# Will this change to a Trainium2 kernel pass its check?

The kernel runs 3 model parts in a row (starcoder3, gmlpb, pe) on the 8 cores of one Trainium2 chip. It is written with Tile and Bass and kept as a source tree under src/, which a build step joins into one file. The check builds it, runs it in the instruction-level simulator with the race detector on, and compares the outputs with a reference. The source before the change passes.

## The change

~~~diff
--- a/src/gmlp/order.py
+++ b/src/gmlp/order.py
@@ -20,7 +20,7 @@
             plan.load_win1(s, (2,), s.m["sv"])
         else:
             eplan.load(s, ("w_q",), s.m["sv"])
-        fill(s, 3)
+        fill(s, 4 if b else 3)
         gate.mix(s, b, big)
         if b == 0:
             plan.load_win1(s, (3,), s.m["gate"])
--- a/src/pe/order.py
+++ b/src/pe/order.py
@@ -6,41 +6,44 @@
     B = s.banks.ring
     consts.build_late(s)
     qkv.tables(s, B(1, 2))
-    fill(s, 4)
+    fill(s, 3)
     enter.own_columns(s, s.pid["pool"])
     plan.store_y1(s)
     enter.normalise(s, [B(i) for i in (1, 2, 3, 4)])
     down.pull(s)
+    down.send(s, 3)
+    down.send(s, 4)
     big, small = B(1, 2), B(3, 4)
-    for n in ("w_k", "w_q", "w_v"):
+    sr, tr, mr = B(6, 7), B(3, 4), B(5)
+    for n in ("w_k", "w_q"):
         qkv.evacuate(s, n, qkv.block(s, n, big), big, small)
-    qkv.turn_v(s, small)
-    down.send(s, 3)
-    sr, tr, mr = B(1, 2), B(3, 4), B(5)
+    v = qkv.block(s, "w_v", big)
     for u in range(9):
         if u < 6:
             attend.scores(s, u, sr)
             attend.soften(s, u, sr)
+        if u == 1:
+            qkv.evacuate(s, "w_v", v, big, small)
+            qkv.turn_v(s, small)
         if u in (5, 8):
             attend.product(s, (u - 5) // 3, mr)
         if 2 <= u < 8:
             attend.turn(s, u - 2, tr)
-        if u in (1, 2, 4, 5, 6):
+        if u in (1, 2):
             fill(s, 1)
     attend.send(s)
     fill(s, 99)
     s.m["down_over"] = [(s.pe, s.pe.n)]
     down.own_pulled(s)
     down.send_rows(s, 1)
+    down.own(s, 3, 0, 80, B(0), s.act)
+    down.own(s, 4, 0, 80, B(0), s.act)
     for t in range(3):
         out.tile(s, t, B(1, 2))
     out.send_stats(s)
-    down.send(s, 4)
-    down.own(s, 3, 0, 80, B(0), s.act)
+    down.send_rows(s, 2)
     out.normalise(s, B(3))
     down.send(s, 5, after=s.m["eh2"])
-    down.own(s, 4, 0, 80, B(0), s.act)
-    down.send_rows(s, 2)
     mlp.up(s, B(1, 2, 3))
     out.send_residual(s)
     mlp.down(s, B(4, 5, 6, 7))
--- a/src/pe/plan.py
+++ b/src/pe/plan.py
@@ -12,14 +12,14 @@
     s.ehT, s.eh2, s.ex2s = a.take("ehT", [128, 8, T]), a.take("eh2", [128, 8, T]), a.take("ex2s", [48, 8, 128])
     s.eq, s.ek, s.evT = (a.take(n, [128, T]) for n in ("eq", "ek", "evT"))
     s.ev = a.take("ev", [128, TILES, 128])
-    s.exn = Ring([a.take(f"exn{i}", [128, 512]) for i in range(2)])
+    s.exn = Ring([a.take(f"exn{i}", [128, 512]) for i in range(3)])
     s.epT = Ring([a.take(f"epT{i}", [128, TILES, T]) for i in range(2)])
     s.e_soft = softmax.rings(a, "esm", T)
     s.emix, s.ehown = a.take("emix", [128, T]), a.take("ehown", [128, T])
     s.ex2, s.exown = a.take("ex2", [128, TILES, 128]), a.take("exown", [128, TILES, 128])
     s.ehid = a.take("ehid", [128, 4, T])
     s.ehn = Ring([a.take(f"ehn{i}", [128, 128]) for i in range(2)])
-    s.ejunk = a.take("ejunk", [128, 128])
+    s.ejunk = region(s, "F", 24 * 1024 + 1792).take("ejunk", [128, 128])
     s.epart, s.egot, s.y2 = b.take("epart", [128, TILES, D]), b.take("egot", [128, 8, D]), b.take("y2", [48, D])
     s.elm = region(s, "E", 28672).take("elm", [48, D])
     s.ebo = region(s, "F", 24 * 1024 + 1536).take("ebo", [1, 128])
--- a/src/star/order.py
+++ b/src/star/order.py
@@ -91,7 +91,7 @@
     for t in range(5):
         for third, _ in enumerate(out.tile(s, t, wo)):
             next(s.attention, None)
-            if t in (2, 3) and third == 1:
+            if t in (2, 3) and third == 0:
                 norm2.turn(s, t - 2, s.flip_ring)
         norm2.send_stats(s, t)
         if t:
@@ -115,7 +115,7 @@
     s.down_ring = B(5, 6, 7, 0)
     for m in range(6):
         up.block(s, 1, m, ring)
-        if m == 2:
+        if m == 4:
             for t in range(2):
                 down.partial(s, 0, t, s.down_ring, (s.dve, s.act)[t % 2])
             down.send(s, 0, 0, 2)
@@ -128,6 +128,7 @@
     s.bulk = iter([(0, 4)] + [(j, t) for j in range(1, 6) for t in range(5)])
     fill(s, 1)
     down.send(s, 0, 4, 1)
+    fill(s, 2)
     down.own(s, 0, 0, 64, s.down_ring, s.act)
 def fill(s, n):
     for _ in range(n):
~~~

## Review

The diff adds fill(s, 2) before down.own in src/star/order.py and moves down.partial and down.send to m == 4 and norm2.turn to third == 0. Which sends, fills and rings surround those hunks in that file, and what does fill take from s.bulk?

~~~text
$ cat -n src/star/order.py | sed -n '80,150p'
80	        if u >= 3 and u % 3 == 2:
81	            attend.product(s, (u - 5) // 3 + 0, s.mix_ring)
82	            attend.send(s, (u - 5) // 3)
83	        if 2 <= u < 17:
84	            attend.turn(s, u - 2, s.flip_ring)
85	        yield
86	def back(s):
87	    B = s.banks.ring
88	    wo = B(0, 1)
89	    for _ in range(5):
90	        next(s.attention)
91	    for t in range(5):
92	        for third, _ in enumerate(out.tile(s, t, wo)):
93	            next(s.attention, None)
94	            if t in (2, 3) and third == 1:
95	                norm2.turn(s, t - 2, s.flip_ring)
96	        norm2.send_stats(s, t)
97	        if t:
98	            norm2.normalise(s, t - 1)
99	    s.m["mixall_read"] = [(s.pe, s.pe.n)]
100	    attention_over = [(s.pe, s.pe.n), (s.dve, s.dve.n), (s.act, s.act.n), (s.pool, s.pool.n), *s.m["mix_read"]]
101	    ring = B(2, 3, 4)
102	    up.block(s, 0, 0, ring)
103	    norm2.turn(s, 2, s.flip_ring)
104	    norm2.normalise(s, 4)
105	    up.block(s, 0, 1, ring)
106	    norm2.turn(s, 3, s.flip_ring)
107	    up.block(s, 0, 2, ring)
108	    norm2.turn(s, 4, s.flip_ring)
109	    down.send_residual(s)
110	    for m in range(3, 6):
111	        up.block(s, 0, m, ring)
112	    down.load(s, [s.m["h2", 4], *s.m["mixall_read"], *(s.m["acc", 1, j] for j in range(3)), s.m["vT", 1], s.m["kv_read", 1]])
113	    gplan.load_first(s, attention_over)
114	    down.add_bias(s)
115	    s.down_ring = B(5, 6, 7, 0)
116	    for m in range(6):
117	        up.block(s, 1, m, ring)
118	        if m == 2:
119	            for t in range(2):
120	                down.partial(s, 0, t, s.down_ring, (s.dve, s.act)[t % 2])
121	            down.send(s, 0, 0, 2)
122	    up_over = [(s.pe, s.pe.n), (s.act, s.act.n)]
123	    for t in (2, 3):
124	        down.partial(s, 0, t, s.down_ring, (s.dve, s.act)[t % 2])
125	    down.send(s, 0, 2, 2)
126	    gplan.load_second(s, up_over, s.m["got", 0])
127	    eplan.load_early(s, up_over)
128	    s.bulk = iter([(0, 4)] + [(j, t) for j in range(1, 6) for t in range(5)])
129	    fill(s, 1)
130	    down.send(s, 0, 4, 1)
131	    down.own(s, 0, 0, 64, s.down_ring, s.act)
132	def fill(s, n):
133	    for _ in range(n):
134	        j, t = next(s.bulk, (None, None))
135	        if j is None:
136	            return
137	        down.partial(s, j, t, s.down_ring, s.act)
138	        if (j, t) == (2, 4):
139	            down.signal(s)
~~~

s.bulk holds (0, 4) and then five t for each j from 1 to 5, fill passes each pair to down.partial on s.act, and pair (2, 4) triggers down.signal. What do partial, send, own and signal in src/star/down.py write, wait for and count, now that every later fill stands at another pair?

~~~text
$ cat -n src/star/down.py | sed -n '1,80p'
1	from src.common.fold import fold
2	from src.common.kit import ALU, rows
3	from src.common.plan import region
4	from src.star.config import N, CHUNKS, TILES, D
5	GROUPS = ((0, 1), (1, 2), (3, 3))
6	ROWS = ((0, 1), (1, 2), (3, 2), (5, 1))
7	def place(s):
8	    s.wd = region(s, "B").take("wd", [128, 6, D])
9	    e = region(s, "E")
10	    one = e.take("part1", [128, TILES, 1024])
11	    s.bd80 = region(s, "E").take("bd80", [80, D])
12	    s.part = [region(s, "E", 10240).take("part0", [128, TILES, 512]), one, e.take("part2", [128, TILES, 1536])]
13	    s.red = region(s, "E", 25600).take("red", [80, 1024])
14	    s.got0 = region(s, "G", s.xown_byte).take("got0", [80, 8, 512])
15	    s.got = region(s, "D").take("got", [80, 8, 1536])
16	    s.y0 = region(s, "C").take("y0", [80, D])
17	    s.all0 = [s.nc.dram_tensor(f"all0_{r}", [640, 512 * n], s.y0.dtype) for r, (_, n) in enumerate(ROWS)]
18	def load(s, after):
19	    s.m["bd80"] = s.stream.load(s.bd80, s.ins[N + "b_down"].partition_broadcast(80), after)
20	    s.m["wd"] = s.stream.slices(s.wd, rows(s.ins[N + "w_down"]), 1)
21	def send_residual(s):
22	    s.m["x2s"] = s.exchange.scatter("x2", s.x2s, s.x2, "R (S p) i f -> S (i p) R f", [s.m["x2", t] for t in range(TILES)])
23	    s.m["residual_sent"] = s.exchange.read
24	def add_bias(s):
25	    x = s.x2s.rearrange("p R f -> p (R f)")
26	    s.dve.wait(s.m["x2s"], s.m["bd80"])
27	    s.m["x2b"] = s.dve.mark(s.dve.e.tensor_tensor(x, x, s.bd80, ALU.add))
28	def partial(s, j, t, ring, clock):
29	    pe = s.pe
30	    g = next(i for i, (f, n) in enumerate(GROUPS) if f <= j < f + n)
31	    at = 512 * (j - GROUPS[g][0])
32	    c = next(i for i, (f, n) in enumerate(CHUNKS) if f <= t < f + n)
33	    b, ps = ring.take(pe)
34	    pe.wait(s.m["hid", c])
35	    for k in range(6):
36	        pe.wait(s.m["wd"][k])
37	        last = pe.e.matmul(ps, lhsT=s.hid[:, k, t * 128 : (t + 1) * 128], rhs=s.wd[:, k, j * 512 : (j + 1) * 512], start=k == 0, stop=k == 5)
38	    done = pe.mark(last)
39	    over = (s.m["mixall_read"], s.m.get("x2b"), s.m["part_sent", 0] if g == 2 else None)
40	    clock.wait(done, *over)
41	    out = s.part[g][:, t, at : at + 512]
42	    mark = clock.mark(clock.e.copy(out, ps) if clock is s.act else clock.e.tensor_copy(out, ps))
43	    ring.give(b, mark)
44	    s.m.setdefault(("partial", g), {})[j, t] = mark
45	def signal(s):
46	    s.m["ready"] = s.exchange.signal("rdy", list(s.m["partial", 1].values()))
47	def pull(s):
48	    s.m["sum"], s.m["part_read"] = s.exchange.pull("dn1", s.red, s.part[1], "R (S p) i f -> S (i p) f", s.m["ready"])
49	def own_pulled(s):
50	    s.dve.wait(s.m["sum"], s.m["x2b"])
51	    x = s.x2s.rearrange("p R f -> p (R f)")
52	    mark = s.dve.mark(s.dve.e.tensor_tensor(s.y0[:, 512:1536], s.red, x[:, 512:1536], ALU.add))
53	    s.m["y0", 1] = s.m["y0", 2] = mark
54	def send(s, j, t0=0, n=TILES, after=None):
55	    g = 2 if j else 0
56	    at = slice(512 * (j - 3), 512 * (j - 2)) if j else slice(0, 512)
57	    got = s.got if j else s.got0
58	    marks = [m for (jj, t), m in s.m["partial", g].items() if jj == j and t0 <= t < t0 + n]
59	    if (j, t0) == (0, 0):
60	        marks.append(s.exchange.signal("free", [s.m["residual_sent"], *s.m["h_read"]]))
61	    mark = s.exchange.scatter(f"dn{j}_{t0}", got[16 * t0 : 16 * (t0 + n), :, at], s.part[g][:, t0 : t0 + n, at], "R (S p) i f -> S (i p) R f", [*marks, after])
62	    s.m.setdefault(("got", j), []).append(mark)
63	    s.m.setdefault(("part_sent", g), []).append(s.exchange.read)
64	def own(s, j, first, last, ring, clock):
65	    js = slice(j * 512, (j + 1) * 512)
66	    got = s.got[:, :, 512 * (j - 3) : 512 * (j - 2)] if j else s.got0
67	    res = (s.c["ident"][:last, :last], s.x2s.rearrange("p R f -> p (R f)")[:last, js], s.m["x2b"])
68	    b, ps, mark = fold(s, got, last, s.m["got", j], ring, [res])
69	    clock.wait(mark)
70	    out, src = s.y0[first:last, js], ps[first:last]
71	    done = clock.mark(clock.e.copy(out, src) if clock is s.act else clock.e.tensor_copy(out, src))
72	    ring.give(b, done)
73	    s.m["folded", j] = mark
74	    s.m["y0", j] = [*s.m.get(("y0", j), []), done]
75	def send_rows(s, r):
76	    f, w = ROWS[r]
77	    out = s.all0[r][:, :].rearrange("(i s p) f -> s i p f", s=8, p=16)
78	    ready = [s.m["y0", j] for j in range(f, f + w)]
79	    s.m["all0", r] = s.exchange.to_root(f"y0_{r}", lambda rank: out[rank], s.y0[:, f * 512 : (f + w) * 512], ready)
~~~

down.send picks only the partial marks that exist at that moment, so an early send of 3 or 4 is guarded only if all five of its pairs were filled before; part0 and part2 share region E, guarded by part_sent. How many fills, sends, pulls and ring users does src/gmlp/order.py issue?

~~~text
$ cat -n src/gmlp/order.py | sed -n '1,60p'
1	from src.gmlp import enter, gate, plan, pos
2	from src.pe import plan as eplan
3	from src.star import down
4	from src.star.order import fill
5	def run(s):
6	    ring, big = s.banks.ring(1, 2), s.banks.ring(3, 4)
7	    x, ready = s.y0[:64, :512], list(s.m["y0", 0])
8	    for b in (0, 1):
9	        enter.norm_in(s, b, x, ready)
10	        fill(s, 2)
11	        if b == 0:
12	            down.own(s, 0, 64, 80, s.down_ring, s.act)
13	        enter.turn(s, b, ring)
14	        enter.project(s, b, big)
15	        if b == 0:
16	            win0_over = (s.pe, s.pe.n)
17	        pos.turn(s, b, ring, s.act)
18	        enter.send_side(s, b)
19	        if b == 0:
20	            plan.load_win1(s, (2,), s.m["sv"])
21	        else:
22	            eplan.load(s, ("w_q",), s.m["sv"])
23	        fill(s, 3)
24	        gate.mix(s, b, big)
25	        if b == 0:
26	            plan.load_win1(s, (3,), s.m["gate"])
27	            plan.load_rest1(s)
28	        fill(s, 2)
29	        out = (s.gX, s.y1)[b]
30	        ready = [gate.leave(s, b, ring, x, out)]
31	        if b == 0:
32	            down.send_rows(s, 0)
33	            s.sp.wait(win0_over, (s.pe, s.pe.n))
34	            eplan.load(s, ("w_k",), None)
35	        x = out
36	    eplan.load(s, ("w_v",), s.m["gate"])
37	    gate.send(s, ready[0])
38	    eplan.load(s, ("w_o", "w_up", "w_down"), s.m["all1", 0])
39	    eplan.load_scales(s)
40	    s.m["block1_over"] = [(s.pe, s.pe.n), (s.dve, s.dve.n), (s.act, s.act.n)]
~~~

src/gmlp/order.py holds part of the fill count; src/pe/order.py, named in the diff, holds the rest. Where do its fills stand against down.pull and the moved down.send of 3 and 4, and which banks do the rings there use?

~~~text
$ cat -n src/pe/order.py | sed -n '1,60p'
1	from src.common import consts
2	from src.pe import attend, enter, mlp, out, plan, qkv
3	from src.star import down
4	from src.star.order import fill
5	def run(s):
6	    B = s.banks.ring
7	    consts.build_late(s)
8	    qkv.tables(s, B(1, 2))
9	    fill(s, 4)
10	    enter.own_columns(s, s.pid["pool"])
11	    plan.store_y1(s)
12	    enter.normalise(s, [B(i) for i in (1, 2, 3, 4)])
13	    down.pull(s)
14	    big, small = B(1, 2), B(3, 4)
15	    for n in ("w_k", "w_q", "w_v"):
16	        qkv.evacuate(s, n, qkv.block(s, n, big), big, small)
17	    qkv.turn_v(s, small)
18	    down.send(s, 3)
19	    sr, tr, mr = B(1, 2), B(3, 4), B(5)
20	    for u in range(9):
21	        if u < 6:
22	            attend.scores(s, u, sr)
23	            attend.soften(s, u, sr)
24	        if u in (5, 8):
25	            attend.product(s, (u - 5) // 3, mr)
26	        if 2 <= u < 8:
27	            attend.turn(s, u - 2, tr)
28	        if u in (1, 2, 4, 5, 6):
29	            fill(s, 1)
30	    attend.send(s)
31	    fill(s, 99)
32	    s.m["down_over"] = [(s.pe, s.pe.n)]
33	    down.own_pulled(s)
34	    down.send_rows(s, 1)
35	    for t in range(3):
36	        out.tile(s, t, B(1, 2))
37	    out.send_stats(s)
38	    down.send(s, 4)
39	    down.own(s, 3, 0, 80, B(0), s.act)
40	    out.normalise(s, B(3))
41	    down.send(s, 5, after=s.m["eh2"])
42	    down.own(s, 4, 0, 80, B(0), s.act)
43	    down.send_rows(s, 2)
44	    mlp.up(s, B(1, 2, 3))
45	    out.send_residual(s)
46	    mlp.down(s, B(4, 5, 6, 7))
47	    down.own(s, 5, 0, 80, B(0), s.act)
48	    down.send_rows(s, 3)
49	    mlp.own(s, B(1, 2))
~~~

Fills before the moved sends are 1 + 2 + (2 + 3 + 2) + (2 + 4 + 2) + 3 = 21, exactly (0, 4) through (4, 4), and down_ring takes banks 5, 6, 7, 0 beside the new sr = B(6, 7) and mr = B(5). How does a ring in src/common/banks.py hand a bank over between users?

~~~text
$ cat -n src/common/banks.py | sed -n '1,40p'
1	from src.common.kit import BF
2	class Banks:
3	    def __init__(self, arena):
4	        self.ap = [b[:, :] for b in arena.banks]
5	        self.credit = [[] for _ in self.ap]
6	    def ring(self, *ids):
7	        return BankRing(self, ids)
8	class BankRing:
9	    def __init__(self, banks, ids):
10	        self.banks, self.ids, self.n = banks, ids, 0
11	    def take(self, clock):
12	        i = self.ids[self.n % len(self.ids)]
13	        self.n += 1
14	        marks, self.banks.credit[i] = self.banks.credit[i], None
15	        assert marks is not None, "the bank's last reader comes later in the program"
16	        clock.wait(*marks)
17	        return i, self.banks.ap[i]
18	    def give(self, i, *marks):
19	        self.banks.credit[i] = [*(self.banks.credit[i] or []), *marks]
20	def half(bank):
21	    return bank.bitcast(BF)
~~~

take asserts the bank was given and waits on the last marks, so a bank still held by block w_v would be refused, not raced. ejunk moves to region F at byte 26368, behind ebo. Who else takes space from region F, and where are exn and ejunk used, across src?

~~~text
$ grep -rnE 'region\(s?, ?"?F|def region|REGION|ejunk|\.exn\b|\.sizes|def take|Arena\(|\("[A-G]", ?[0-9]|"F"' src
src/pe/plan.py:7:    f, a, c, b = region(s, "F"), region(s, "A"), region(s, "C", 6144), region(s, "B")
src/pe/plan.py:15:    s.exn = Ring([a.take(f"exn{i}", [128, 512]) for i in range(2)])
src/pe/plan.py:22:    s.ejunk = a.take("ejunk", [128, 128])
src/pe/plan.py:25:    s.ebo = region(s, "F", 24 * 1024 + 1536).take("ebo", [1, 128])
src/pe/enter.py:21:        slot, xn = s.exn.take(dve)
src/pe/enter.py:27:        s.exn.give(slot, done)
src/pe/out.py:24:    s.m["ex2", t] = act.mark(act.e.activation(s.ejunk, s.ex2[:, t], ACT.Square, accum_out=s.est[:, t, 1:2]))
src/common/clock.py:30:    def take(self, clock):
src/common/arena.py:24:    def take(self, name, shape, dtype=BF):
src/common/banks.py:11:    def take(self, clock):
src/common/state.py:10:        self.arena = Arena(nc, stack)
src/common/plan.py:10:    "F": (180, 206),
src/common/plan.py:12:def region(s, span, first=0, last=None):
src/gmlp/plan.py:5:    f, c, a = region(s, "F"), region(s, "C", 6144), region(s, "A")
src/star/first.py:7:    f, b, d = region(s, "F"), region(s, "B"), region(s, "D")
src/star/attend.py:7:    f = region(s, "F")
src/star/out.py:11:    tail = region(s, "F", 24 * 1024)
~~~

F spans 180 to 206 in src/common/plan.py, and src/star/out.py line 11 opens a region at F 24 * 1024, the kilobytes that ebo and the moved ejunk use. Which tensors does that tail hold, how many bytes do they reach, and who reads them?

~~~text
$ cat -n src/star/out.py | sed -n '1,50p'
1	from concourse import bass
2	from src.common.kit import ALU, ACT, rows
3	from src.common.plan import region
4	from src.star.config import N, TILES
5	def place(s):
6	    c, g = region(s, "C"), s.g
7	    s.wo = c.take("wo", [128, 24, 384])
8	    s.xown_byte = g.at_ - g.first
9	    s.xown = g.take("xown", [128, TILES, 384])
10	    s.x2 = g.take("x2", [128, TILES, 384])
11	    tail = region(s, "F", 24 * 1024)
12	    s.bo = tail.take("bo", [1, 384])
13	    s.junk = tail.take("junk", [128, 384])
14	def load(s, pid):
15	    st, x = s.stream, s.ins[N + "x"].rearrange("(t p) n -> p t n", p=128)
16	    s.m["xown"] = st.load(s.xown, x[:, :, bass.ds(pid * 384, 384)])
17	    s.m["bo"] = st.load(s.bo, s.ins[N + "b_o"].unsqueeze(0))
18	    s.m["wo"] = st.slices(s.wo, rows(s.ins[N + "w_o"]), 12)
19	def tile(s, t, ring):
20	    pe, dve, act = s.pe, s.dve, s.act
21	    b, ps = ring.take(pe)
22	    pe.wait(s.m["bo"], s.m["ones"])
23	    pe.e.matmul(ps[:, :384], lhsT=s.c["ones"][:1, :], rhs=s.bo, start=True, stop=False)
24	    pe.wait(s.m["mixall", t])
25	    for k in range(24):
26	        pe.wait(s.m["wo"][k])
27	        last = pe.e.matmul(ps[:, :384], lhsT=s.mixall[t][:, k // 3, k % 3], rhs=s.wo[:, k], start=False, stop=k == 23)
28	        if k % 8 == 7 and k < 23:
29	            yield
30	    done = pe.mark(last)
31	    st = s.norm_st[:, t]
32	    dve.wait(done, s.m["xown"])
33	    x2 = dve.mark(dve.e.scalar_tensor_tensor(s.x2[:, t], ps[:, :384], 1.0, s.xown[:, t], ALU.mult, ALU.add, accum_out=st[:, 0:1]))
34	    ring.give(b, x2)
35	    act.wait(x2, s.m.get(("x2", t - 1)))
36	    s.m["x2", t] = act.mark(act.e.activation(s.junk, s.x2[:, t], ACT.Square, accum_out=st[:, 1:2]))
37	    yield
~~~

bo and junk are 384 columns each and end at F 24 * 1024 + 1536 if two bytes per element, so ebo and then ejunk would follow unshared by them. exn grows in region A, shifting every later take. What else does src/pe/plan.py place in F, A, C and B, in what order and against which loads?

~~~text
$ cat -n src/pe/plan.py | sed -n '1,62p'
1	from src.common import softmax
2	from src.common.clock import Ring
3	from src.common.kit import F32, rows
4	from src.common.plan import region
5	from src.pe.config import N, T, D, TILES
6	def place(s):
7	    f, a, c, b = region(s, "F"), region(s, "A"), region(s, "C", 6144), region(s, "B")
8	    s.ew = {n: f.take("e" + n, [128, k, m]) for n, k, m in (("w_k", 8, 128), ("w_q", 8, 128), ("w_v", 8, 128), ("w_o", 8, 128), ("w_up", 8, 512), ("w_down", 4, D))}
9	    s.all1 = c.take("all1", [128, 4, 512])
10	    s.emixall = c.take("emixall", [128, 8, T])
11	    s.els = c.take("els", [128, 128])
12	    s.ehT, s.eh2, s.ex2s = a.take("ehT", [128, 8, T]), a.take("eh2", [128, 8, T]), a.take("ex2s", [48, 8, 128])
13	    s.eq, s.ek, s.evT = (a.take(n, [128, T]) for n in ("eq", "ek", "evT"))
14	    s.ev = a.take("ev", [128, TILES, 128])
15	    s.exn = Ring([a.take(f"exn{i}", [128, 512]) for i in range(2)])
16	    s.epT = Ring([a.take(f"epT{i}", [128, TILES, T]) for i in range(2)])
17	    s.e_soft = softmax.rings(a, "esm", T)
18	    s.emix, s.ehown = a.take("emix", [128, T]), a.take("ehown", [128, T])
19	    s.ex2, s.exown = a.take("ex2", [128, TILES, 128]), a.take("exown", [128, TILES, 128])
20	    s.ehid = a.take("ehid", [128, 4, T])
21	    s.ehn = Ring([a.take(f"ehn{i}", [128, 128]) for i in range(2)])
22	    s.ejunk = a.take("ejunk", [128, 128])
23	    s.epart, s.egot, s.y2 = b.take("epart", [128, TILES, D]), b.take("egot", [128, 8, D]), b.take("y2", [48, D])
24	    s.elm = region(s, "E", 28672).take("elm", [48, D])
25	    s.ebo = region(s, "F", 24 * 1024 + 1536).take("ebo", [1, 128])
26	    s.all2 = s.nc.dram_tensor("all2", [T, D], s.y2.dtype)
27	    s.out1 = s.nc.dram_tensor("out1", [512, 512], s.y2.dtype)
28	    g = region(s, "G", 2304, 4864)
29	    s.ecos, s.esin = g.take("ecos", [128, T]), g.take("esin", [128, T])
30	    s.eraw = [g.take(f"eraw{i}", [128, TILES, 32]) for i in range(2)]
31	    q = region(s, "G", s.xown_byte, s.xown_byte + 4096)
32	    r = region(s, "G", s.xown_byte + 8192, s.q_byte)
33	    s.ewide = Ring([r.take("ewide0", [128, TILES, 128])])
34	    s.e_rope = [Ring([x.take(f"erope_{n}{i}", [128, T]) for i in range(2)]) for n, x in zip("sab", (q, q, r))]
35	    s.est, s.egot_st, s.etot = q.take("est", [128, TILES, 2], F32), q.take("egot_st", [128, 8, TILES, 2], F32), q.take("etot", [128, TILES, 2], F32)
36	    s.esmall, s.eln = q.take("esmall", [128, 4, TILES], F32), q.take("eln", [128, TILES, 8], F32)
37	def load_early(s, after):
38	    st, ins = s.stream, s.ins
39	    s.m["etab"] = [st.load(r, ins[N + n].rearrange("(p t) w -> p t w", p=128), after) for n, r in zip(("cos", "sin"), s.eraw)]
40	    s.m["ebo"] = st.load(s.ebo, ins[N + "b_o"].unsqueeze(0))
41	    s.m["ebd"] = st.load(s.rows_c[96:97, :], ins[N + "b_down"].unsqueeze(0))
42	def load(s, names, after):
43	    s.sp.wait(after)
44	    for n in names:
45	        s.m["e", n] = s.stream.slices(s.ew[n], rows(s.ins[N + n]), 8)
46	def load_scales(s):
47	    s.m["els"] = s.stream.load(s.els, s.ins[N + "ls_a"].partition_broadcast(128))
48	    s.m["elm"] = s.stream.load(s.elm, s.ins[N + "ls_m"].partition_broadcast(48), s.m["mixall_read"])
49	def store_y1(s):
50	    s.m["out1"] = s.stream.load(s.out1[:, :].rearrange("(i p) f -> p i f", p=128), s.all1, [s.m["all1", 0], s.m["all1", 3]])
~~~

Region A holds ehT through ehn with ex2s, ev and the rings exn, epT, e_soft and ehn, and the change moves epT, e_soft, emix, ex2 and ehid up by 1024 bytes. Late fills still read hid and wd, and own reads x2s. How wide is each region, and who else lives in A, D and B?

~~~text
$ grep -rnE 'region\(s, ?"[ABCDG]|"[A-G]": \(|"(hid|x2s|yT|y1|gX|h2|mixall)|\b(a|d)\.take\("(h|x|g|y|s|w)|raise |assert |y_own|T, ?D ?=|T = |TILES = ' src
src/pe/config.py:2:T, D, TILES = 384, 1024, 3
src/pe/plan.py:7:    f, a, c, b = region(s, "F"), region(s, "A"), region(s, "C", 6144), region(s, "B")
src/pe/plan.py:13:    s.eq, s.ek, s.evT = (a.take(n, [128, T]) for n in ("eq", "ek", "evT"))
src/pe/plan.py:16:    s.epT = Ring([a.take(f"epT{i}", [128, TILES, T]) for i in range(2)])
src/pe/plan.py:28:    g = region(s, "G", 2304, 4864)
src/pe/plan.py:31:    q = region(s, "G", s.xown_byte, s.xown_byte + 4096)
src/pe/plan.py:32:    r = region(s, "G", s.xown_byte + 8192, s.q_byte)
src/pe/plan.py:48:    s.m["elm"] = s.stream.load(s.elm, s.ins[N + "ls_m"].partition_broadcast(48), s.m["mixall_read"])
src/schedule.py:31:    g = s.g = region(s, "G")
src/schedule.py:37:    early = s.early = region(s, "A")
src/common/clock.py:38:        assert marks is not None, "the slot's last readers come later in the program"
src/common/arena.py:9:        assert nc.sbuf_base >= self.start + SBUF_BYTES
src/common/arena.py:15:        assert byte % 32 == 0 and byte + n <= SBUF_BYTES, (name, byte, n)
src/common/arena.py:16:        assert name not in self.names, name
src/common/arena.py:30:        assert self.at_ <= self.last, (name, self.at_, self.last)
src/common/banks.py:15:        assert marks is not None, "the bank's last reader comes later in the program"
src/common/plan.py:4:    "G": (0, 30),
src/common/plan.py:5:    "A": (30, 66),
src/common/plan.py:6:    "B": (66, 102),
src/common/plan.py:7:    "C": (102, 120),
src/common/plan.py:8:    "D": (120, 150),
src/common/plan.py:9:    "E": (150, 180),
src/common/plan.py:10:    "F": (180, 206),
src/common/exchange.py:70:        assert all(a == total or not a for a in arrivals), arrivals
src/build.py:87:            assert isinstance(n.ctx, ast.Load) and n.lineno == n.end_lineno, f"{at}: not supported"
src/gmlp/gate.py:64:        s.m["all1", first] = s.exchange.gather(f"y1_{first}", out, in_, "R (i p) f -> S (R p) i f", [ready], p=16)
src/gmlp/plan.py:5:    f, c, a = region(s, "F"), region(s, "C", 6144), region(s, "A")
src/gmlp/plan.py:6:    s.win = [f.take("win0", [128, 4, 3072]), a.take("win1", [128, 4, 3072])]
src/gmlp/plan.py:7:    s.wout = [c.take("wout0", [128, 12, 512]), a.take("wout1", [128, 12, 512])]
src/gmlp/plan.py:8:    d = region(s, "D")
src/gmlp/plan.py:9:    s.wpos_raw = d.take("wpos_raw", [128, 4, 512])
src/gmlp/plan.py:10:    old = region(s, "G", s.xown_byte)
src/gmlp/plan.py:11:    s.posT = [old.take(f"posT{b}", [128, 4, 512]) for b in (0, 1)]
src/gmlp/plan.py:12:    s.gX = d.take("gX", [64, 512], F32)
src/gmlp/plan.py:13:    s.gxn, s.ghT = d.take("gxn", [64, 512]), d.take("ghT", [128, 4, 64])
src/gmlp/plan.py:15:    s.sv, s.mixed = d.take("sv", [128, 4, 192]), d.take("mixed", [128, 4, 192])
src/gmlp/plan.py:16:    s.gate, s.gpT = d.take("gate", [64, 8, 192]), d.take("gpT", [128, 12, 64])
src/gmlp/plan.py:19:    s.rows_a, s.rows_c = d.take("rows_a", [128, 1024]), region(s, "D", 28672).take("rows_c", [128, 1024])
src/gmlp/plan.py:20:    s.y1 = region(s, "D", 27648).take("y1", [64, 512])
src/gmlp/plan.py:21:    s.gsm, s.gtmp = d.take("gsm", [128, 48], F32), d.take("gtmp", [64, 512], F32)
(71 lines in all)
~~~

got covers D 0 to 8 * 1536 * 2 = 24576, over the gmlp scratch wpos_raw, gX and gxn; A holds 36 * 1024 bytes. The earlier sends of 3 and 4 must not reach a core still in gmlp. In which engine order does src/common/exchange.py issue signal, pull, scatter and gather, and on which semaphores?

~~~text
$ cat -n src/common/exchange.py | sed -n '1,80p'
1	from concourse.replica_groups import CoreAddress, get_dma_mask_from_physical, logical_to_physical_core_id
2	from src.common.clock import Count
3	from src.common.kit import ALU
4	ALL = [list(range(8))]
5	LANES = 6
6	ROOT_TOTAL = 96
7	class Exchange:
8	    def __init__(self, tc, pool):
9	        self.tc, self.pool, self.n = tc, pool, 0
10	        self.lanes = [Count(tc, f"sent{i}") for i in range(LANES)]
11	        self.last, self.reads = [None] * LANES, []
12	    def _lane(self):
13	        i = self.n % LANES
14	        self.n += 1
15	        self.pool.wait(self.last[i])
16	        return i, self.lanes[i]
17	    def _send(self, name, out, in_, after, sizes, **form):
18	        arrived = Count(self.tc, "x_" + name)
19	        barrier = {} if self.n else dict(bir_kernel_barrier=ALL)
20	        i, lane = self._lane()
21	        self.pool.wait(*after)
22	        self.pool.e.remote_dma_broadcast_einops(out, in_, arrived.sem, lane.sem, sizes=sizes or None, **form, **barrier)
23	        self.last[i] = self.read = lane.expect(self.pool.e.remote_dma_broadcast_local_sem_inc)
24	        return arrived.expect(16)
25	    def signal(self, name, after=()):
26	        arrived = Count(self.tc, "x_" + name)
27	        i, lane = self._lane()
28	        self.pool.wait(*after)
29	        ins = self.pool.e.remote_sem_update_broadcast(arrived.sem, lane.sem).ins
30	        self.last[i] = lane.expect(ins.local_sem_inc())
31	        return arrived.expect(ins.remote_sem_inc())
32	    def pull(self, name, out, in_, pattern, ready, **sizes):
33	        read = Count(self.tc, "x_" + name)
34	        i, lane = self._lane()
35	        self.pool.wait(ready)
36	        ins = self.pool.e.remote_dma_broadcast_einops(out, in_, read.sem, lane.sem, reduce=pattern, op=ALU.add, sizes=sizes or None).ins
37	        self.last[i] = lane.expect(self.pool.e.remote_dma_broadcast_local_sem_inc)
38	        self.reads.append(read.expect(ins.remote_sem_inc()))
39	        return self.last[i], self.reads[-1]
40	    def gather(self, name, out, in_, pattern, after=(), **sizes):
41	        return self._send(name, out, in_, after, sizes, repeat=pattern)
42	    def scatter(self, name, out, in_, pattern, after=(), **sizes):
43	        return self._send(name, out, in_, after, sizes, rearrange=pattern)
44	    def to_root(self, name, out_of, in_, after=()):
45	        return self._direct(name, lambda rank: [(0, out_of(rank), in_)], 16, ROOT_TOTAL, after)
46	    def to_group(self, name, parts_of, after=()):
47	        near = lambda rank: [(4 * (rank // 4) + r, out, in_) for out, in_ in parts_of(rank) for r in range(4)]
48	        n = 16 * len(near(0))
49	        return self._direct(name, near, n, n, after)
50	    def _direct(self, name, sends_of, most, total, after):
51	        arrived = Count(self.tc, "x_" + name)
52	        i, lane = self._lane()
53	        self.pool.wait(*after)
54	        local, arrivals = {}, [0] * 8
55	        for arm in self.pool.e.switch_core_id():
56	            rank, base = arm.logical % 8, arm.logical - arm.logical % 8
57	            engines = 0
58	            for to, out, in_ in sends_of(rank):
59	                phys = logical_to_physical_core_id(base + to, arm.node_id_4)
60	                peer, mask = CoreAddress.from_physical(phys), get_dma_mask_from_physical(arm.pa.phys, phys)
61	                self.pool.e.remote_dma(out, in_, arrived.sem, lane.sem, peer.pnc, peer.rid, mask)
62	                engines += mask.bit_count()
63	                if rank not in local:
64	                    arrivals[to] += mask.bit_count()
65	            local[rank] = engines
66	            if engines < most:
67	                self.pool.e.nop().then_inc(lane.sem, most - engines)
68	            if total == ROOT_TOTAL and rank:
69	                self.pool.e.nop().then_inc(arrived.sem, total)
70	        assert all(a == total or not a for a in arrivals), arrivals
71	        self.last[i] = self.read = lane.expect(most)
72	        return arrived.expect(total)
~~~

Exchange issues everything on pool in program order, one arrival semaphore per name and six lanes each waited before reuse, so names cannot mix. Left open: banks 6, 7 and 5 held over a fill, pool's wait on all1 before the sends, softmax ring bytes. Which src/pe lines take, give or wait for these?

~~~text
$ grep -rnE 'Ring\(|def (rings|scores|soften|product|turn|turn_v|block|evacuate|own_columns|normalise|fold)|(ring|big|small)\.(take|give)|"all1"|block1_over|pool, |pid\[' src
src/pe/mlp.py:8:        b, ps = ring.take(pe)
src/pe/mlp.py:15:        ring.give(b, mark)
src/pe/mlp.py:21:            b, ps = ring.take(pe)
src/pe/mlp.py:30:            ring.give(b, mark)
src/pe/mlp.py:41:    ring.give(b, marks[1])
src/pe/order.py:10:    enter.own_columns(s, s.pid["pool"])
src/pe/plan.py:9:    s.all1 = c.take("all1", [128, 4, 512])
src/pe/plan.py:15:    s.exn = Ring([a.take(f"exn{i}", [128, 512]) for i in range(2)])
src/pe/plan.py:16:    s.epT = Ring([a.take(f"epT{i}", [128, TILES, T]) for i in range(2)])
src/pe/plan.py:21:    s.ehn = Ring([a.take(f"ehn{i}", [128, 128]) for i in range(2)])
src/pe/plan.py:33:    s.ewide = Ring([r.take("ewide0", [128, TILES, 128])])
src/pe/plan.py:34:    s.e_rope = [Ring([x.take(f"erope_{n}{i}", [128, T]) for i in range(2)]) for n, x in zip("sab", (q, q, r))]
src/pe/plan.py:50:    s.m["out1"] = s.stream.load(s.out1[:, :].rearrange("(i p) f -> p i f", p=128), s.all1, [s.m["all1", 0], s.m["all1", 3]])
src/pe/enter.py:6:def own_columns(s, pid):
src/pe/enter.py:8:    s.pool.wait(s.m["all1", 0], s.m["block1_over"])
src/pe/enter.py:10:def normalise(s, rings):
src/pe/enter.py:12:    dve.wait(s.m["all1", 0], s.m["block1_over"])
src/pe/enter.py:28:    act.wait(s.m["block1_over"])
src/pe/attend.py:3:def scores(s, u, ring):
src/pe/attend.py:6:    b, ps = ring.take(pe)
src/pe/attend.py:10:def soften(s, u, ring):
src/pe/attend.py:13:def turn(s, u, ring):
src/pe/attend.py:21:def product(s, h, ring):
src/pe/attend.py:24:    b, ps = ring.take(pe)
src/pe/attend.py:32:    ring.give(b, s.m["emix", h])
src/pe/qkv.py:9:def block(s, name, ring):
src/pe/qkv.py:11:    i, ps = ring.take(pe)
src/pe/qkv.py:17:def evacuate(s, name, acc, ring, rot_ring):
src/pe/qkv.py:24:        ring.give(i, s.m["evT"])
src/pe/qkv.py:28:    ring.give(i, mark)
src/pe/qkv.py:33:def turn_v(s, ring):
src/pe/qkv.py:34:    i, ps = ring.take(s.pe)
src/pe/qkv.py:41:    ring.give(i, s.m["ev"])
src/pe/out.py:8:    b, ps = ring.take(pe)
src/pe/out.py:19:    ring.give(b, m)
src/pe/out.py:29:def normalise(s, ring):
src/pe/out.py:32:    b, ps = ring.take(pe)
src/pe/out.py:41:    ring.give(b, mark)
src/schedule.py:28:        with tc.If(s.pid["sp"] == 0):
src/schedule.py:38:    s.wide = Ring([early.take(f"wide{i}", [128, 5, 128]) for i in range(2)])
(118 lines in all)
~~~

pool waits all1 and block1_over in own_columns (src/pe/enter.py line 8) before the sends, product gives bank 5 itself, but attend.soften's give of 6 and 7 is not printed, nor the bytes of softmax.rings in region A. What do rings allocate and when does src/common/softmax.py give the score bank?

~~~text
$ cat -n src/common/softmax.py | sed -n '1,50p'
1	from src.common.banks import half
2	from src.common.clock import Ring
3	from src.common.kit import BF, F32, ALU, ACT, AX
4	class Rings:
5	    def __init__(self, region, name, width):
6	        self.e = Ring([region.take(f"{name}_e{i}", [128, width]) for i in range(3)])
7	        self.p = Ring([region.take(f"{name}_p{i}", [128, width]) for i in range(3)])
8	        self.c = Ring([region.take(f"{name}_c{i}", [128, 8], F32) for i in range(4)])
9	def rings(region, name, width):
10	    return Rings(region, name, width)
11	def rows(s, b, ps, n, scored, ring, r, last):
12	    dve, act = s.dve, s.act
13	    ci, c = r.c.take(dve)
14	    dve.wait(scored)
15	    m = dve.mark(dve.e.tensor_reduce(c[:, 0:1], ps[:, :n], AX.X, ALU.max, negate=True))
16	    ei, e = r.e.take(act)
17	    act.wait(m)
18	    ex = act.mark(act.e.activation(e[:, :n], ps[:, :n], ACT.Exp, bias=c[:, 0:1], scale=1.0, accum_out=c[:, 1:2]))
19	    ring.give(b, ex)
20	    dve.wait(ex)
21	    inv = dve.mark(dve.e.reciprocal(c[:, 2:3], c[:, 1:2]))
22	    pi, p = r.p.take(last)
23	    last.wait(inv)
24	    done = last.mark(last.e.tensor_scalar(p[:, :n], e[:, :n], c[:, 2:3], None, ALU.mult))
25	    r.e.give(ei, done)
26	    r.c.give(ci, done)
27	    return pi, p, done
28	def turn(s, pi, p, ready, nb, out, ring, clock, r):
29	    b, ps = ring.take(s.pe)
30	    s.pe.wait(ready, s.m["ident"])
31	    for k in range(nb):
32	        last = s.pe.e.transpose(half(ps)[:, k * 128 : (k + 1) * 128], p[:, k * 128 : (k + 1) * 128], s.c["ident"])
33	    done = s.pe.mark(last)
34	    r.p.give(pi, done)
35	    clock.wait(done)
36	    src = half(ps)[:, : nb * 128].rearrange("p (b t) -> p b t", t=128)
37	    ins = clock.e.copy(out, src) if clock is s.act else clock.e.tensor_copy(out, src)
38	    mark = clock.mark(ins)
39	    ring.give(b, mark)
40	    return mark
~~~

softmax.py line 19 gives the score bank right after the exponential, and rings add 6 * 768 + 4 * 32 = 4736 bytes, so A ends at 31744 + 4736 = 36480 of 36864. Still open are the lines of norm2.turn, its target memory and the unprinted takes in region D. Does the changed kernel pass with these weighed as unlikely to fire?

## Verdict

1. The change moves fills, the sends of 3 and 4, the w_v evacuation, banks and ejunk, and adds one exn slot.
2. Most weight: down.send collects existing marks alone (down.py line 58). Before it, fills are now 1 + 2 + 7 + 8 + 3 = 21, exactly (0, 4) to (4, 4). Both sends carry all five marks. Formerly 19 covered 3, and the loop covered 4.
3. got overlaps gmlp scratch in D. pool waits all1 and block1_over (enter.py line 8) before pull and both sends. Unprinted takes in D stay open, likely harmless.
4. Banks: fills use 5, 6, 7, 0. Softmax line 19 gives 6 or 7 before the fill, product gives 5 (attend.py line 32), and take waits for those marks. w_v's bank 1 or 2 has no other taker until out.tile.
5. Memory: A takes 31744 + 4736 = 36480 of 36864 bytes. ejunk takes F 26368 to 26624, after ebo, ending exactly at 26 * 1024; bo and junk end at 26112.
6. Queues: own 3 and 4 need sends already issued on pool; send_rows 2 follows both own calls. Semaphores are per name and six lanes are waited before reuse. No cycle was found.
7. Partial at m == 4 keeps its waits. norm2.turn one third earlier still follows normalise(t - 2); its target memory was not read, so it stays open, likely safe.

Forecast: passes.

## The check

~~~text
tile_stack_starcoder3_gmlpb_pe.py: 39 modules, 1663 lines
Relative error of output 0 in the simulator: 5.265e-03
Relative error of output 1 in the simulator: 7.726e-03
Relative error of output 2 in the simulator: 8.421e-03
1 passed
~~~

## What the pass rests on

The kernel passed, and the 21 fills before the send of 4 are the choice with the most weight. Pair (4, 4) lands in part2 at E 10240 + 4 * 3072 + 1024 = 23552. Which other tensors are placed in region E or C, so that a send without that fill would find their bytes?

~~~text
$ grep -rnE 'region\(s, ?"[CE]"|\b(e|mixall|tail)\w*\.take|mixall ?=' src/star
src/star/down.py:9:    e = region(s, "E")
src/star/down.py:10:    one = e.take("part1", [128, TILES, 1024])
src/star/down.py:11:    s.bd80 = region(s, "E").take("bd80", [80, D])
src/star/down.py:12:    s.part = [region(s, "E", 10240).take("part0", [128, TILES, 512]), one, e.take("part2", [128, TILES, 1536])]
src/star/down.py:13:    s.red = region(s, "E", 25600).take("red", [80, 1024])
src/star/down.py:16:    s.y0 = region(s, "C").take("y0", [80, D])
src/star/first.py:10:    s.wk, s.wv = s.early.take("wk", [128, 24, 32]), s.early.take("wv", [128, 24, 32])
src/star/first.py:13:    s.ln_small = s.early.take("ln_small", [80, 48], F32)
src/star/first.py:14:    s.ln_all = s.early.take("ln_all", [128, TILES, 2], F32)
src/star/attend.py:11:    e = region(s, "E")
src/star/attend.py:12:    s.mixall = [e.take(f"mixall{t}", [128, 8, 3, 128]) for t in range(TILES)]
src/star/out.py:6:    c, g = region(s, "C"), s.g
src/star/out.py:12:    s.bo = tail.take("bo", [1, 384])
src/star/out.py:13:    s.junk = tail.take("junk", [128, 384])
~~~

Each mixall tile has 8 * 3 * 128 * 2 = 6144 bytes in region E, so bytes 23552 to 24576, where pair (4, 4) of part2 lies, were mixall3 before (18432 to 24576). Does the send of 4 fail when the first fill in src/pe/order.py is one pair shorter and the loop fills (4, 4) later?

down.send collects only partial marks that exist when it is called, so the first fill of three in src/pe/order.py, which brings the total to 21, is what puts the mark of (4, 4) into the send of 4. With two, the total is 20, (4, 4) is filled in the attention loop at u == 1, and nothing orders the scatter's read of part2 after act's copy. The scatter should read bytes of mixall3, or race with the copy if it reads late.

~~~diff
--- a/src/pe/order.py
+++ b/src/pe/order.py
@@ -6,7 +6,7 @@
     B = s.banks.ring
     consts.build_late(s)
     qkv.tables(s, B(1, 2))
-    fill(s, 3)
+    fill(s, 2)
     enter.own_columns(s, s.pid["pool"])
     plan.store_y1(s)
     enter.normalise(s, [B(i) for i in (1, 2, 3, 4)])
~~~

A bad read is likely: the scatter of 4 should read part2 where mixall3 was last written, reported as potentially conflicting; less likely the race detector reports act's copy into part2 against the scatter first.

~~~text
tile_stack_starcoder3_gmlpb_pe.py: 39 modules, 1663 lines
E   concourse.bass_interp.WorkerFailure: Worker process crashed during simulation: 1 (exit code 1), 7 (exit code 1), 8 (exit code 1)
E   Worker 1 raised RuntimeError: Attempt to read data for sbuf tensor timed_kernel/part2_202 (id: 107) accessed memory that's potentially conflicting with
E     - timed_kernel/mixall3_196 (debug: Some(OpDebugInfo(OpDebugInfoData { op_name: None, tensorizer_id: None, filename: Some("tile_stack_starcoder3_gmlpb_pe.py"), lineno: Some(93), bass_funcname: Some("common_arena__Arena.at"), kernel_name: Some("test_tile_stack_starcoder3_gmlpb_pe:timed_kernel"), 
E    [len(self.mem_ids) = 195]
E   caused by RuntimeError: in instruction I-22144: OpDebugInfo(OpDebugInfoData { op_name: None, tensorizer_id: None, filename: Some("tile_stack_starcoder3_gmlpb_pe.py"), lineno: Some(146), bass_funcname: Some("common_exchange__Exchange._send"), kernel_name: Some("test_tile_stack_starcoder3_gmlpb_pe:timed_kernel"), 
E   (The other workers' errors are in this exception's `raised`, and on stderr.)
1 failed
~~~

## Why

In src/star/down.py, send collects the partial marks that exist when it is called, and pool waits for those before the scatter. In the changed version 1 + 2 + 7 + 8 + 3 = 21 pairs are filled before the sends of 3 and 4 in src/pe/order.py, so the mark of (4, 4) exists. With only the last 3 made 2, the run failed: worker 1 reported a read of part2 potentially conflicting with mixall3, in an instruction from Exchange._send. The runs do not isolate the bank rings, the third exn slot, ejunk's place or the moved norm2.turn. In these runs, the kernel held where each send of 3 or 4 followed its five fills, and failed where the send of 4 preceded the fill of (4, 4).

Read before the verdict: src/star/order.py:80-150, src/star/down.py:1-80, src/gmlp/order.py:1-60, src/pe/order.py:1-60, src/common/banks.py:1-40, src/star/out.py:1-50, src/pe/plan.py:1-62, src/common/exchange.py:1-80, src/common/softmax.py:1-50.
